# Will this change to a Trainium2 kernel pass its check?

The kernel runs 3 model parts in a row (nomic, lumina, bloom560) on the 8 cores of one Trainium2 chip. It is written with Tile and Bass and kept as a source tree under src/, which a build step joins into one file. The check builds it, runs it in the instruction-level simulator with the race detector on, and compares the outputs with a reference. The source before the change passes.

## The change

~~~diff
--- a/src/lumina/ffn.py
+++ b/src/lumina/ffn.py
@@ -43,12 +43,13 @@
         k.free[bank] = act.do([done], nc.scalar.copy, part[:, :, o : o + 2, :].rearrange("p r o j -> p o r j"), src)
         next(side, None)
     k.t[f"l_hid_free{q % 2}"] = done
-def rows(k, q, by_pe=False):
+def rows(k, q, pe_bank=None):
     nc, pe, act, dve = k.nc, k.pe, k.act, k.dve
-    parts, yT, x = k.at(f"l_sum{q}"), k.at("l_yT"), k.at("l_res")[:, :, 32 * q : 32 * q + 32]
-    if by_pe:
-        total = k.bank(3)[:, 0:384]
-        pe.wait(k.free[3])
+    parts, yT, x = k.at(f"l_sum{q}"), k.at(f"l_yT{q % 2}"), k.at("l_res")[:, :, 32 * q : 32 * q + 32]
+    bank = pe_bank or 3
+    if pe_bank:
+        total = k.bank(bank)[:, 0:384]
+        pe.wait(k.free[bank])
         for r in range(8):
             inst = nc.tensor.matmul(total, k.ident, parts[:, r, :], start=r == 0, stop=r == 7)
         done = pe.tick(inst)
@@ -62,16 +63,17 @@
             done = dve.do([dve.now], nc.vector.tensor_tensor, s[:, n, :], s[:, n, :], s[:, m, :], ADD)
             yield
     gate = mod(k, 5).unsqueeze(2).to_broadcast([128, KB, 32])
-    k.free[3] = done = dve.do([done, k.free[3]], nc.vector.tensor_tensor, k.at("l_y")[:], total.rearrange("p (b j) -> p b j", b=KB), gate, MUL)
+    k.free[bank] = done = dve.do([done, k.free[bank], k.t.get("l_y")], nc.vector.tensor_tensor, k.at("l_y")[:], total.rearrange("p (b j) -> p b j", b=KB), gate, MUL)
     yield
-    ready = dve.do([done], nc.vector.tensor_tensor, yT[:], k.at("l_y")[:], x, ADD)
+    ready = k.t["l_y"] = dve.do([done, k.t.get(f"l_yT{q % 2}")], nc.vector.tensor_tensor, yT[:], k.at("l_y")[:], x, ADD)
     yield
     for half in range(2):
         yield
-        ps = k.bank(3, BF)[0:32, 0:768]
-        pe.wait(ready, k.free[3])
+        ps = k.bank(bank, BF)[0:32, 0:768]
+        pe.wait(ready, k.free[bank])
         for i in range(6):
             inst = nc.tensor.transpose(ps[:, 128 * i : 128 * i + 128], yT[:, 6 * half + i, :], k.ident)
         lane, copy = (act, nc.scalar.copy) if half else (dve, nc.vector.tensor_copy)
-        ready = k.free[3] = lane.do([pe.tick(inst)], copy, k.at(f"l_rows{q}")[:, 768 * half : 768 * half + 768], ps)
+        k.t[f"l_yT{q % 2}"] = pe.tick(inst)
+        ready = k.free[bank] = lane.do([k.t[f"l_yT{q % 2}"]], copy, k.at(f"l_rows{q}")[:, 768 * half : 768 * half + 768], ps)
 
--- a/src/lumina/plan.py
+++ b/src/lumina/plan.py
@@ -25,7 +25,7 @@
     over = {**pack(tail["l_tanh0"].at, ("l_mT", (128, KB, OWN), BF), ("l_sq", (128, KB, OWN), BF)), **pack(tail["l_h0"].at, ("l_xb", (128, KB, OWN), BF))}
     assert tail["l_hid1"].end <= attn["b_keys"].at and tail["l_res"].end <= at
     down = pack(attn["b_keys"].at, *((f"l_part{i}", (128, 8, KB, 32), BF) for i in range(2)))
-    last = pack(tail["l_c"].at, ("l_y", (128, KB, 32), F32), ("l_yT", (128, KB, 32), BF))
+    last = pack(tail["l_c"].at, ("l_y", (128, KB, 32), F32), ("l_yT0", (128, KB, 32), BF), ("l_yT1", (128, KB, 32), BF))
     sums = pack(tail["l_hid1"].end, ("l_s", (128, 4, KB * 32), F32))
     return {**front, **attn, **tail, **over, **down, **last, **sums}
 def loads_mod(ins):
--- a/src/schedule.py
+++ b/src/schedule.py
@@ -105,7 +105,7 @@
     ex.send("sum2", flat(k.at("l_part0")))
     ex.send_to_first({"y1_0": k.at("l_rows0")[:]})
     with section(k, "lumina_ffn3"):
-        side = both(l_ffn.rows(k, 1), after(12, l_ffn.rows(k, 2)), after(9, b_ffn.steps(k)))
+        side = both(l_ffn.rows(k, 1), after(9, b_ffn.steps(k)))
         l_ffn.hidden(k, 3, side)
         l_ffn.down(k, 3, side)
     ex.send("sum3", flat(k.at("l_part1")))
@@ -113,11 +113,11 @@
         for _ in side:
             pass
     ex.send("b_parts", k.at("b_part")[:])
-    ex.send_to_first({f"y1_{q}": k.at(f"l_rows{q}")[:] for q in (1, 2)}, lambda: [store_y1(k, ex, q) for q in range(3)])
+    ex.send_to_first({"y1_1": k.at("l_rows1")[:]}, lambda: [store_y1(k, ex, q) for q in range(2)])
     with section(k, "lumina_rows3"):
-        for _ in l_ffn.rows(k, 3, by_pe=True):
+        for _ in both(l_ffn.rows(k, 2, 2), l_ffn.rows(k, 3, 3)):
             pass
-    ex.send_to_first({"y1_3": k.at("l_rows3")[:]}, lambda: store_y1(k, ex, 3))
+    ex.send_to_first({f"y1_{q}": k.at(f"l_rows{q}")[:] for q in (2, 3)}, lambda: [store_y1(k, ex, q) for q in (2, 3)])
     with section(k, "bloom_final"):
         final.run(k)
     k.nc.scalar.dma_start(k.outs[2][:, :], k.at("b_y2")[:])
~~~

## Review

The diff changes rows in src/lumina/ffn.py: a bank argument, two l_yT tiles and new waits on l_y. Which banks do hidden and down use, and what do the unchanged lines of rows wait on?

~~~text
$ cat -n src/lumina/ffn.py | sed -n '1,78p'
1	from src.common.names import ADD, BF, MUL, TANH
2	from src.lumina.config import FB, KB
3	from src.lumina.mod import mod
4	def take(k):
5	    units = {n: [k.stream.take(f"l_{n}", *([None] if n == "down" else [])) for _ in range(3)] for n in ("gate", "up", "down")}
6	    k.t["l_units"] = units
7	    k.t["l_gate"], k.t["l_up"] = (lambda b, f, n=n: units[n][b // 4][:, b % 4, f * 128 : f * 128 + 128] for n in ("gate", "up"))
8	    k.t["l_down"] = lambda b, o: units["down"][o // 4][:, b, o % 4 * 128 : o % 4 * 128 + 128]
9	def hidden(k, q, side):
10	    nc, pe, act, dve = k.nc, k.pe, k.act, k.dve
11	    x, hid = k.at(f"l_h2_{q}")[:].rearrange("p r (b j) -> p b r j", b=KB), k.at(f"l_hid{q % 2}")
12	    act_free = k.t.get(f"l_hid_free{q % 2}")
13	    for f in range(FB):
14	        i = f % 2
15	        banks, done = (4 + i, 6 + i), []
16	        tanh, silu = k.at(f"l_tanh{i}"), k.at(f"l_silu{i}")
17	        for bank, w in zip(banks, (k.t["l_gate"], k.t["l_up"])):
18	            ps = k.bank(bank)[:, 0:256]
19	            pe.wait(k.free[bank])
20	            for b in range(KB):
21	                inst = nc.tensor.matmul(ps, w(b, f), x[:, b], start=b == 0, stop=b == KB - 1)
22	            done.append(pe.tick(inst))
23	            if bank == banks[0]:
24	                t = act.do([done[0], k.t.get(f"l_tanh{i}")], nc.scalar.activation, tanh[:], ps, TANH, scale=0.5)
25	                s = k.free[bank] = k.t[f"l_tanh{i}"] = dve.do([t], nc.vector.scalar_tensor_tensor, silu[:], tanh[:], 1.0, ps, ADD, MUL)
26	            next(side, None)
27	        if (q, f) == (3, FB - 1):
28	            for unit in k.t["l_units"]["gate"] + k.t["l_units"]["up"]:
29	                k.stream.release(unit, done[1])
30	        k.free[banks[1]] = k.t["l_hid"] = dve.do([s, done[1], act_free], nc.vector.scalar_tensor_tensor, hid[:, f, :], silu[:], 0.5, ps, MUL, MUL)
31	def down(k, q, side):
32	    nc, pe, act = k.nc, k.pe, k.act
33	    part, hid = k.at(f"l_part{q % 2}"), k.at(f"l_hid{q % 2}")
34	    pe.wait(k.t["l_hid"], *(unit.ready for unit in k.t["l_units"]["down"]))
35	    for o in range(0, KB, 2):
36	        bank = 4 + o // 2 % 4
37	        pe.wait(k.free[bank])
38	        for i in range(2):
39	            for b in range(FB):
40	                inst = nc.tensor.matmul(k.bank(bank)[:, 256 * i : 256 * i + 256], k.t["l_down"](b, o + i), hid[:, b, :], start=b == 0, stop=b == FB - 1)
41	        done = pe.tick(inst)
42	        src = k.bank(bank).rearrange("p (o r j) -> p o r j", o=2, r=8)
43	        k.free[bank] = act.do([done], nc.scalar.copy, part[:, :, o : o + 2, :].rearrange("p r o j -> p o r j"), src)
44	        next(side, None)
45	    k.t[f"l_hid_free{q % 2}"] = done
46	def rows(k, q, by_pe=False):
47	    nc, pe, act, dve = k.nc, k.pe, k.act, k.dve
48	    parts, yT, x = k.at(f"l_sum{q}"), k.at("l_yT"), k.at("l_res")[:, :, 32 * q : 32 * q + 32]
49	    if by_pe:
50	        total = k.bank(3)[:, 0:384]
51	        pe.wait(k.free[3])
52	        for r in range(8):
53	            inst = nc.tensor.matmul(total, k.ident, parts[:, r, :], start=r == 0, stop=r == 7)
54	        done = pe.tick(inst)
55	    else:
56	        s = k.at("l_s")
57	        total = s[:, 0, :]
58	        for n in range(4):
59	            dve.do([], nc.vector.tensor_tensor, s[:, n, :], parts[:, n, :], parts[:, n + 4, :], ADD)
60	            yield
61	        for n, m in ((0, 2), (1, 3), (0, 1)):
62	            done = dve.do([dve.now], nc.vector.tensor_tensor, s[:, n, :], s[:, n, :], s[:, m, :], ADD)
63	            yield
64	    gate = mod(k, 5).unsqueeze(2).to_broadcast([128, KB, 32])
65	    k.free[3] = done = dve.do([done, k.free[3]], nc.vector.tensor_tensor, k.at("l_y")[:], total.rearrange("p (b j) -> p b j", b=KB), gate, MUL)
66	    yield
67	    ready = dve.do([done], nc.vector.tensor_tensor, yT[:], k.at("l_y")[:], x, ADD)
68	    yield
69	    for half in range(2):
70	        yield
71	        ps = k.bank(3, BF)[0:32, 0:768]
72	        pe.wait(ready, k.free[3])
73	        for i in range(6):
74	            inst = nc.tensor.transpose(ps[:, 128 * i : 128 * i + 128], yT[:, 6 * half + i, :], k.ident)
75	        lane, copy = (act, nc.scalar.copy) if half else (dve, nc.vector.tensor_copy)
76	        ready = k.free[3] = lane.do([pe.tick(inst)], copy, k.at(f"l_rows{q}")[:, 768 * half : 768 * half + 768], ps)
~~~

hidden and down take banks 4 to 7 (lines 14-15, 35-36); rows takes bank 3, and l_y is one tile, with a yield between its write (line 65) and its read (line 67). From the schedule hunk: what surrounds lumina_ffn3 and lumina_rows3, and what is placed ahead of them?

~~~text
$ cat -n src/schedule.py | sed -n '62,125p'
62	        setup.constants(k)
63	        cache.load(k)
64	        l_attend.run(k)
65	    ex.send("l_mix", k.at("l_mix")[:])
66	    with section(k, "lumina_oproj"):
67	        setup.run(k, 1)
68	        l_oproj.run(k)
69	    for q in range(4):
70	        with section(k, f"lumina_h{q}"):
71	            l_oproj.quarter(k, q)
72	        ex.send(f"h2_{q}", k.at(f"l_h{q}")[:].rearrange("p b j -> p (b j)"))
73	    ex.send("x16", k.at("b_x16")[:].rearrange("p b t -> p (b t)"))
74	    with section(k, "bloom_keys"):
75	        cache.keys(k, range(8, 16), 2, act_only=True)
76	        warm(k, 4, 8)
77	def after(n, side):
78	    for _ in range(n):
79	        yield
80	    yield from side
81	def both(*sides):
82	    while [side for side in sides if next(side, side) is not side]:
83	        yield
84	def lumina_ffn_and_bloom(k, ex):
85	    with section(k, "lumina_ffn0"):
86	        l_ffn.take(k)
87	        side = first.steps(k)
88	        l_ffn.hidden(k, 0, side)
89	        l_ffn.down(k, 0, side)
90	    ex.send("b_part0", k.at("b_part0")[:].rearrange("p b t -> p (b t)"))
91	    ex.send("sum0", flat(k.at("l_part0")))
92	    side = after(8, b_attend.steps(k))
93	    with section(k, "lumina_ffn1"):
94	        l_ffn.hidden(k, 1, side)
95	        l_ffn.down(k, 1, side)
96	    ex.send("sum1", flat(k.at("l_part1")))
97	    ex.next_group()
98	    with section(k, "lumina_ffn2"):
99	        rows = l_ffn.rows(k, 0)
100	        l_ffn.hidden(k, 2, both(side, rows))
101	        l_ffn.down(k, 2, both(side, rows))
102	        for _ in both(side, rows):
103	            pass
104	    ex.send("b_mix", k.at("b_mix")[:])
105	    ex.send("sum2", flat(k.at("l_part0")))
106	    ex.send_to_first({"y1_0": k.at("l_rows0")[:]})
107	    with section(k, "lumina_ffn3"):
108	        side = both(l_ffn.rows(k, 1), after(12, l_ffn.rows(k, 2)), after(9, b_ffn.steps(k)))
109	        l_ffn.hidden(k, 3, side)
110	        l_ffn.down(k, 3, side)
111	    ex.send("sum3", flat(k.at("l_part1")))
112	    with section(k, "bloom_parts"):
113	        for _ in side:
114	            pass
115	    ex.send("b_parts", k.at("b_part")[:])
116	    ex.send_to_first({f"y1_{q}": k.at(f"l_rows{q}")[:] for q in (1, 2)}, lambda: [store_y1(k, ex, q) for q in range(3)])
117	    with section(k, "lumina_rows3"):
118	        for _ in l_ffn.rows(k, 3, by_pe=True):
119	            pass
120	    ex.send_to_first({"y1_3": k.at("l_rows3")[:]}, lambda: store_y1(k, ex, 3))
121	    with section(k, "bloom_final"):
122	        final.run(k)
123	    k.nc.scalar.dma_start(k.outs[2][:, :], k.at("b_y2")[:])
124	    for q in range(4):
125	        k.nc.scalar.dma_start(quarter(k, q)[0], k.at(f"l_rows{q}")[:])
~~~

Lines 81-83 step each side of both once per round, so rows(2) writes l_y, then rows(3) writes l_y, before rows(2) reads it. Hazards: that overwrite; its order on dve; banks 2 and 3; l_yT bytes; send_to_first grouping; l_sum lifetimes. Where are the lane methods do, tick and wait, and k.at, bank and free defined?

~~~text
$ grep -rnE 'def (do|tick|wait|now|at|bank|send|send_to_first|next_group|store_y1|warm|flat|section)\b|free = |self\.free|k\.free =|l_yT|"l_y"|"l_c"|f"l_rows|"l_s"' src
src/schedule.py:116:    ex.send_to_first({f"y1_{q}": k.at(f"l_rows{q}")[:] for q in (1, 2)}, lambda: [store_y1(k, ex, q) for q in range(3)])
src/schedule.py:125:        k.nc.scalar.dma_start(quarter(k, q)[0], k.at(f"l_rows{q}")[:])
src/schedule.py:126:def flat(part):
src/schedule.py:130:def store_y1(k, ex, q):
src/common/warm.py:1:def warm(k, bank, n):
src/common/section.py:3:def section(k, name):
src/common/arena.py:25:        self.bank_free = [None] * 8
src/common/arena.py:26:    def at(self, name):
src/common/arena.py:32:    def bank(self, i, dtype=F32, n=1):
src/common/core.py:16:        self.at, self.bank, self.free = self.arena.at, self.arena.bank, self.arena.bank_free
src/common/stream.py:15:        self.free = [(i, None) for i in range(slots)]
src/common/stream.py:28:            slots = [s for s in self.free if i < self.late or s[0] in self.kept]
src/common/stream.py:31:            self.free.remove(slots[0])
src/common/stream.py:49:        self.free.append((self.slot[unit.number], ticket))
src/common/lanes.py:5:    def tick(self, inst):
src/common/lanes.py:9:    def wait(self, *tickets):
src/common/lanes.py:15:    def do(self, tickets, call, *args, **kw):
src/common/lanes.py:19:    def now(self):
src/common/lanes.py:24:    def tick(self, inst):
src/common/swiglu.py:9:        self.done, self.tanh_free, self.silu_free = {}, {}, {}
src/common/attn.py:8:        self.bank, self.free = k.bank, k.free
src/common/attn.py:12:        self.maxed, self.exped, self.pt_free, self.negm_free = {}, {}, {}, {}
src/common/attn.py:23:                pe.wait(self.free[bank])
src/common/attn.py:26:                self.free[bank] = dve.tick(self.nc.vector.tensor_reduce(part[:, t - t0, j : j + 1], self.bank(bank)[:, 0:w], X, MAX))
src/common/attn.py:35:        pe.wait(self.free[bank], self.maxed[i])
src/common/attn.py:40:        self.free[bank] = self.rows = act.tick(self.nc.scalar.copy(self.b["qT"][64:65, h, t0 * 128 : t1 * 128], self.bank(bank)[64:65, 0 : (t1 - t0) * 128]))
src/common/attn.py:47:        pe.wait(self.free[bank])
src/common/attn.py:50:        self.exped[i] = self.free[bank] = act.tick(self.nc.scalar.activation(self.b["pT"][i % 2][:, b, 0:w], self.bank(bank)[:, 0:w], EXP, scale=0.125))
src/common/attn.py:56:        pe.wait(self.free[bank], self.exped[i])
src/common/attn.py:67:        self.free[bank] = dve.tick(self.nc.vector.tensor_tensor(self.b["mix"][:, t0:t1, h * 64 : h * 64 + 64], out[:, :, 0:64], recip[:, 0:n].unsqueeze(2).to_broadcast([128, n, 64]), MUL))
src/common/plan.py:28:    rows = {f"l_rows{q}": Buffer(recv2[n].at, [32, 1536], BF) for q, n in ((1, "l_mix"), (2, "b_px"), (3, "b_x16s"))}
src/common/linear.py:8:    def at(self, b, col):
src/common/exchange.py:19:    def next_group(self):
src/common/exchange.py:25:    def send(self, name, src):
src/common/exchange.py:30:    def send_to_first(self, sources, store=None):
src/lumina/plan.py:22:        heads, ("l_res", (128, KB, OWN), F32), *((f"l_h{q}", (128, KB, 32), BF) for q in range(4)), ("l_c", (128, KB, OWN), F32),
src/lumina/plan.py:28:    last = pack(tail["l_c"].at, ("l_y", (128, KB, 32), F32), ("l_yT", (128, KB, 32), BF))
src/lumina/plan.py:29:    sums = pack(tail["l_hid1"].end, ("l_s", (128, 4, KB * 32), F32))
src/lumina/ffn.py:12:    act_free = k.t.get(f"l_hid_free{q % 2}")
src/lumina/ffn.py:48:    parts, yT, x = k.at(f"l_sum{q}"), k.at("l_yT"), k.at("l_res")[:, :, 32 * q : 32 * q + 32]
(46 lines in all)
~~~

The grep puts do, tick, wait and now in src/common/lanes.py (lines 5-24), at and bank in arena.py, the sends in exchange.py, and l_rows2 on a receive buffer in common/plan.py line 28. What does do wait on, and does it order two dve instructions that pass no ticket of each other?

~~~text
$ cat -n src/common/lanes.py | sed -n '1,45p'
1	class Lane:
2	    def __init__(self, tc, engine, name):
3	        self.engine, self.name = engine, name
4	        self.sem, self.count, self.seen = tc.alloc_semaphore(name), 0, {}
5	    def tick(self, inst):
6	        inst.then_inc(self.sem, 1)
7	        self.count += 1
8	        return self, self.count
9	    def wait(self, *tickets):
10	        for ticket in tickets:
11	            source, count = ticket or (self, 0)
12	            if self.seen.get(source.name, 0) < count:
13	                self.engine.wait_ge(source.sem, count)
14	                self.seen[source.name] = count
15	    def do(self, tickets, call, *args, **kw):
16	        self.wait(*tickets)
17	        return self.tick(call(*args, **kw))
18	    @property
19	    def now(self):
20	        return self, self.count
21	class Load:
22	    def __init__(self, tc, name):
23	        self.sem, self.name, self.count = tc.alloc_semaphore(name), name, 0
24	    def tick(self, inst):
25	        inst.then_inc(self.sem, 16)
26	        self.count += 16
27	        return self, self.count
~~~

The grep of src/ pointed to src/common/exchange.py lines 19, 25 and 30 for next_group, send and send_to_first, whose grouping the schedule hunk changes. How do the names y1_1, y1_2 and y1_3 map to counts, waits and receive buffers?

~~~text
$ cat -n src/common/exchange.py | sed -n '1,70p'
1	from contextlib import ExitStack
2	from concourse.libnrt import PhysicalAddress, get_dma_mask_from_physical, logical_to_physical_core_id
3	from concourse.mybir import EngineType
4	CORES = 8
5	ARMS = 256
6	ALL = [list(range(CORES))]
7	GATHER, SCATTER = ("R p c -> S p R c", "repeat"), ("R p s f -> s p R f", "rearrange")
8	FIRST = ("to core 0", None)
9	GROUPS = (
10	    {"mod": ("l_mod", GATHER), "n_mix": ("n_recv", SCATTER), "z": ("l_zs", GATHER), "y0": ("y0_rows", FIRST)},
11	    {"l_mix": ("l_recv", SCATTER), "x16": ("b_x16s", GATHER), **{f"h2_{q}": (f"l_h2_{q}", GATHER) for q in range(4)},
12	     "b_part0": ("b_px", GATHER), "sum0": ("l_sum0", SCATTER), "sum1": ("l_sum1", SCATTER)},
13	    {"b_mix": ("b_every", GATHER), "b_parts": ("b_parts", GATHER), "sum2": ("l_sum2", SCATTER), "sum3": ("l_sum3", SCATTER),
14	     **{f"y1_{q}": (f"y1_rows{q}", FIRST) for q in range(4)}},
15	)
16	class Exchange:
17	    def __init__(self, k, dram):
18	        self.k, self.dram, self.stack, self.group = k, dram, ExitStack(), -1
19	    def next_group(self):
20	        self.stack.close()
21	        self.group += 1
22	        self.transfers = GROUPS[self.group]
23	        self.outs = {name: self.dram[buf][:, :] if buf in self.dram else self.k.at(buf)[:] for name, (buf, _) in self.transfers.items()}
24	        self.cc = self.stack.enter_context(self.k.tc.collective(replica_groups=ALL, shared_outs=list(self.outs.values()), sems=len(self.outs)))
25	    def send(self, name, src):
26	        pattern, form = self.transfers[name][1]
27	        out, sem = self._out_and_sem(name)
28	        inc = self.cc.remote_dma_broadcast_einops(out, src, remote_sem=sem, **{form: pattern})
29	        self.cc.wait_inc(sem, inc, acquire=[out])
30	    def send_to_first(self, sources, store=None):
31	        for arm in self.k.tc.SwitchCoreId([EngineType.Pool, EngineType.SP], n=ARMS):
32	            rank = arm.logical % CORES
33	            for name, src in sources.items():
34	                (out, sem), n, to = self._out_and_sem(name), src.shape[0], _address(arm, 0)
35	                if rank == 0:
36	                    self.cc.wait_inc(sem, sum(_mask(arm, r).bit_count() for r in range(1, CORES)), acquire=[out])
37	                else:
38	                    self.cc.remote_dma(out[n * rank : n * rank + n, :], src, remote_sem=sem, pid=to.pnc, routing_id=to.rid, dma_engine_mask=_mask(arm, rank))
39	            if rank == 0 and store:
40	                store()
41	    def _out_and_sem(self, name):
42	        return self.outs[name], self.cc.sems[list(self.transfers).index(name)]
43	    def close(self):
44	        self.stack.close()
45	def _physical(arm, rank):
46	    return logical_to_physical_core_id(arm.logical - arm.logical % CORES + rank, int(arm) // 128)
47	def _address(arm, rank):
48	    return PhysicalAddress.from_phys(_physical(arm, rank))
49	def _mask(arm, rank):
50	    return get_dma_mask_from_physical(_physical(arm, rank), _physical(arm, 0))
~~~

lanes.py lines 9-17: do waits on the tickets it is given and nothing more, so rows(3)'s l_y write waits on neither the write nor the read of rows(2). exchange.py lines 30-40 wait per name on its own semaphore. How does arena.py place tiles and banks?

~~~text
$ cat -n src/common/arena.py | sed -n '1,50p'
1	from src.common.names import BF, F32
2	SLAB = 212_736
3	BYTES = {BF: 2, F32: 4}
4	class Buffer:
5	    def __init__(self, at, shape, dtype):
6	        self.at, self.shape, self.dtype = at, shape, dtype
7	        n = BYTES[dtype]
8	        for s in shape[1:]:
9	            n *= s
10	        self.end = at + (n + 31) // 32 * 32
11	def pack(at, *rows):
12	    out = {}
13	    for name, shape, dtype in rows:
14	        out[name] = Buffer(at, list(shape), dtype)
15	        at = out[name].end
16	    assert at <= SLAB, f"{name} ends at {at}"
17	    return out
18	def end(plan):
19	    return max(b.end for b in plan.values())
20	class Arena:
21	    def __init__(self, nc, base, plan):
22	        self.nc, self.base, self.plan = nc, base, plan
23	        self.tensors, self.used = {}, {}
24	        self.psum = [nc.alloc_psum_tensor(f"banks{i}", [128, 1024], F32) for i in range(0, 8, 2)]
25	        self.bank_free = [None] * 8
26	    def at(self, name):
27	        if name not in self.tensors:
28	            b = self.plan[name]
29	            self.tensors[name] = self.nc.alloc_sbuf_tensor_at(name, b.shape, b.dtype, offset=self.base + b.at)
30	        self.used[name] = self.tensors[name]
31	        return self.used[name]
32	    def bank(self, i, dtype=F32, n=1):
33	        self.used[f"banks{i // 2}"] = self.psum[i // 2]
34	        ap = self.psum[i // 2][:, i % 2 * 512 : (i % 2 + n) * 512]
35	        return ap if dtype == F32 else ap.bitcast(dtype)
~~~

That dve code passes a same-engine ticket at ffn.py lines 62 and 67 leaves open whether the race detector takes two instructions of one engine as ordered by their place in the queue. Which docs lines speak of the race detector or of order within one engine?

~~~text
$ grep -rnE '[Rr]ace|same engine|same-engine|in.order|program order|pipelin' docs
(library or docs, not printed)
~~~

arena.py lines 24-35: fixed SBUF offsets and bare PSUM tensors, and at returns one tensor per name, so lines 26-35 hold no wait. The docs grep did not show same-engine order. Which lines state how the race detector treats two instructions of one engine?

~~~text
$ grep -rnE 'race detect|RaceDetect|detect_race|[Ss]ame.engine .*(race|order|semaphore|wait|pipeline|RAW|WAW)|(race|RAW|WAW|hazard).* same engine' docs/trainium-docs/programming-models
(library or docs, not printed)
~~~

01-bass.md line 203 says that waits within one engine are often needed because the pipelines are deep; it does not say what the simulator reports, and 02-tile.md line 85 concerns pools. For the unwaited dve read of l_y: which library lines define the race check and its treatment of one engine?

~~~text
$ grep -rnE '[Rr]ace.{0,120}(same engine|same-engine|engine|pipelin|in order|in-order)|(same engine|same-engine|in-order).{0,120}[Rr]ac(e|y)\b|class .*Race|vector.?clock' lib/concourse
(library or docs, not printed)
~~~

The grep pointed to lib/concourse/race_detector.pyi lines 41-112 for the race classes and RaceDetector; it did not show the rule for one engine. This look reads that stub from RaceDetector on: does it track an instruction's end apart from its start on the engine, so that a later dve instruction must wait for an earlier one?

~~~text
$ cat -n lib/concourse/race_detector.pyi | sed -n '85,164p'
(library or docs, not printed)
~~~

The stub lines 112-164 showed the DMA and core-barrier methods but not the one-engine rule. The line-65 write by rows(3) and the line-67 read by rows(2) stand on dve with no ticket between them. Which library lines say whether an earlier instruction of the same engine counts as finished?

~~~text
$ grep -rnE 'engine_clock|[Ss]ame.engine.{0,100}(finish|complet|overlap|drain|pipelin|semaphore)|(earlier|previous) instruction.{0,60}(engine).{0,80}(finish|complet|overlap|drain)|own engine.{0,60}(wait|sem)' lib/concourse
(library or docs, not printed)
~~~

The last grep showed a name for an engine clock in race_detector.pyi line 183 but not the one-engine rule. 01-bass.md line 203, found earlier, speaks of waits within one engine. Does the page around it say that an engine's later instruction may start before its earlier one has written, and that such a pair needs a semaphore?

~~~text
$ cat -n docs/trainium-docs/programming-models/01-bass.md | sed -n '165,228p'
(library or docs, not printed)
~~~

01-bass.md lines 198-206 ask for waits across engines where data depends on them and say that waits within one engine are often required, without giving the detector's exact rule. The unwaited dve overwrite of l_y is shown by ffn.py, schedule.py and lanes.py. Still open are other users of bank 2, the bytes of l_yT1 and the l_sum lifetimes. Does the run report the l_y overlap as a data race?

## Verdict

1. The change runs rows(2) and rows(3) under both in lumina_rows3, with banks 2 and 3 and tiles l_yT0 and l_yT1, but with one l_y.
2. Before, rows(3) followed the drained side of lines 113-114, so rows(2) had already read l_y. Now both (schedule.py 81-83) steps rows(2), then rows(3), in each round. The first yield of a PE-summed rows follows the l_y multiply (ffn.py 65-66); the read of l_y is in the next step (67).
3. The dve order is therefore: multiply(2) writes l_y, multiply(3) writes l_y, add(2) reads l_y, add(3) reads l_y.
4. The new guard fails: k.t["l_y"] is set at the add, so multiply(3) sees the ticket of rows(1), not that of rows(2). Its other tickets are its PE sum and bank 3. Of the two multiplies, add(2) waits for multiply(2) only. Lane.do (lanes.py 9-17) adds no wait, and arena.py 26-31 returns one l_y.
5. Thus the write over multiply(2) and the read after multiply(3) have no semaphore between them. 01-bass.md says that waits within one engine are often required, so the detector likely reports a data race; if it did not, rows(2) would carry the product of rows(3) and the values would be wrong.
6. exchange.py 30-40 waits per name, so the regrouped sends share no count. Open, and weighed below l_y: other users of bank 2, the bytes of l_yT1, the lifetimes of l_sum2 and l_rows2.

Forecast: data race.

## The check

~~~text
tile_stack_nomic_lumina_bloom560.py: 45 modules, 1607 lines
E   concourse.bass_interp.WorkerRaceCondition: Worker process crashed during simulation: 1 (exit code 1), 2 (exit code 1), 3 (exit code 1), 4 (exit code 1), 5 (exit code 1), 6 (exit code 1), 7 (exit code 1), 8 (exit code 1)
E   Worker 1 raised bass_rust.RaceCondition: Single-core race (core 0)
E   WRITE(timed_kernel/l_y_5445) without proper synchronization with prior op WRITE(timed_kernel/l_y_5445) which is DVE instruction #464, but this WRITE is only synchronized with DVE instructions through #463.
E   Prior Instruction I-6657 : DVE TensorTensor wait:S[mark]>=18 out=[dt.float32@timed_kernel/l_y_5445_set:[[384, 128], [1, 384]]] in=[dt.float32@banks2_set:[[1024, 128], [1, 384]], dt.float32@timed_kernel/l_mod_96_set+60:[[72, 128], [1, 12], [0, 32]]] op=AluOpType.mult  update:S[dve]++1 layer=timed_kernel
E   Current Instruction I-6667 : DVE TensorTensor wait:S[pe]>=523 out=[dt.float32@timed_kernel/l_y_5445_set:[[384, 128], [1, 384]]] in=[dt.float32@banks2_set+512:[[1024, 128], [1, 384]], dt.float32@timed_kernel/l_mod_96_set+60:[[72, 128], [1, 12], [0, 32]]] op=AluOpType.mult  update:S[dve]++1 layer=timed_kernel
E   Prior WRITE AP: PhysicalAccessPattern(ap=[[384, 128], [1, 384]], offset=0, dtype=dt.float32, dynamic_ap_info=None, memref='timed_kernel/l_y_5445', memsetref='timed_kernel/l_y_5445_set', shape_register=None, bass_ap=None)
E   Current WRITE AP: PhysicalAccessPattern(ap=[[384, 128], [1, 384]], offset=0, dtype=dt.float32, dynamic_ap_info=None, memref='timed_kernel/l_y_5445', memsetref='timed_kernel/l_y_5445_set', shape_register=None, bass_ap=None)
E   Shadow view of prior WRITE:1979
E   Shadow view of current WRITE:1979
E   Prior Instruction Traceback:
E     File "test_sim_stack_nomic_lumina_bloom560.py", line 1161, in test_tile_stack_nomic_lumina_bloom560
E       _rtest()
E     File "test_sim_stack_nomic_lumina_bloom560.py", line 867, in test_tile_stack_nomic_lumina_bloom560
E       _ret = tile_stack_nomic_lumina_bloom560_kernel(tc, ins, outs)
E     File "src/main.py:8, in tile_stack_nomic_lumina_bloom560_kernel
E       schedule__run(tc, ins, outs)
E     File "src/schedule.py:153, in schedule__run
E       schedule__lumina_ffn_and_bloom(k, ex)
E     File "src/schedule.py:118, in schedule__lumina_ffn_and_bloom
E       for _ in schedule__both(lumina_ffn__rows(k, 2, 2), lumina_ffn__rows(k, 3, 3)):
E     File "src/schedule.py:82, in schedule__both
E       while [side for side in sides if next(side, side) is not side]:
E     File "src/lumina/ffn.py:66, in lumina_ffn__rows
E       k.free[bank] = done = dve.do([done, k.free[bank], k.t.get("l_y")], nc.vector.tensor_tensor, k.at("l_y")[:], total.rearrange("p (b j) -> p b j", b=lumina_config__KB), gate, common_names__MUL)
E     File "src/common/lanes.py:17, in do
E       return self.tick(call(*args, **kw))
E   Current Instruction Traceback:
E     File "test_sim_stack_nomic_lumina_bloom560.py", line 1161, in test_tile_stack_nomic_lumina_bloom560
E       _rtest()
E     File "test_sim_stack_nomic_lumina_bloom560.py", line 867, in test_tile_stack_nomic_lumina_bloom560
E       _ret = tile_stack_nomic_lumina_bloom560_kernel(tc, ins, outs)
E     File "src/main.py:8, in tile_stack_nomic_lumina_bloom560_kernel
E       schedule__run(tc, ins, outs)
E     File "src/schedule.py:153, in schedule__run
E       schedule__lumina_ffn_and_bloom(k, ex)
E     File "src/schedule.py:118, in schedule__lumina_ffn_and_bloom
E       for _ in schedule__both(lumina_ffn__rows(k, 2, 2), lumina_ffn__rows(k, 3, 3)):
E     File "src/schedule.py:82, in schedule__both
E       while [side for side in sides if next(side, side) is not side]:
E     File "src/lumina/ffn.py:66, in lumina_ffn__rows
...
E     File "src/common/lanes.py:17, in do
E       return self.tick(call(*args, **kw))
E   caused by RuntimeError: in instruction I-6667: OpDebugInfo(OpDebugInfoData { op_name: None, tensorizer_id: None, filename: Some("tile_stack_nomic_lumina_bloom560.py"), lineno: Some(63), bass_funcname: Some("common_lanes__Lane.do"), kernel_name: Some("test_tile_stack_nomic_lumina_bloom560:timed_kernel"), 
E   (The other workers' errors are in this exception's `raised`, and on stderr.)
1 failed
~~~

## Finding the cause

The run raised a RaceCondition: l_y is written by the bank-3 multiply I-6667 with no wait on the bank-2 multiply I-6657, both from ffn.py line 66 under both. A second l_y tile would separate them. How many bytes does l_c hold, and what lies where the pack of l_y, l_yT0 and l_yT1 would grow?

~~~text
$ cat -n src/lumina/plan.py | sed -n '1,45p'
1	from src.common.arena import end, pack
2	from src.common.names import BF, F32
3	from src.common.stream import matrix
4	from src.lumina.config import KB, KT, OWN
5	def persist(at):
6	    return pack(
7	        at, ("l_cond", (128, 2, 12), F32), ("l_c12", (128, 12), BF), ("l_own", (128, 9), F32), ("l_mod", (128, 8, 9), F32), ("l_scale", (128, 2, 12), F32),
8	        ("l_shift", (128, 12), BF), ("l_xT", (128, 6, OWN), BF), ("l_ln", (128, OWN), F32), ("l_r", (128, OWN), F32),
9	    )
10	def folded(at):
11	    return pack(at, ("l_w", (128, 6, 576), BF), ("l_wt", (128, 576), F32), ("l_bias", (128, 576), BF), ("l_ones", (128, 128), BF))
12	def work(heads, at):
13	    front = pack(
14	        at, ("l_c6", (128, 6, OWN), F32), ("l_sq6", (128, 6, OWN), BF), ("l_z", (128, 6, OWN), BF),
15	        ("l_cos", (128, KT, 32), BF), ("l_sin", (128, KT, 32), BF), ("l_gain", (128, 2, 64), BF), ("l_tabs", (128, 2, 2, KT, 64), BF),
16	        *((f"l_{n}{i}", s, t) for i in range(2) for n, s, t in (
17	            ("raw", (128, 6, 64), BF), ("ra", (128, 6, 64), BF), ("rb", (128, 6, 64), BF), ("rot", (128, 6, 64), BF),
18	            ("sqh", (128, 6, 64), BF), ("ss", (128, 6), F32), ("lnh", (128, 6), F32), ("rs", (128, 6), F32))),
19	    )
20	    attn = pack(at, ("l_pT0", (128, KT, 512), BF), ("l_pT1", (128, KT, 512), BF), ("b_keys", (128, 16, 2, 4, 64), BF))
21	    tail = pack(
22	        heads, ("l_res", (128, KB, OWN), F32), *((f"l_h{q}", (128, KB, 32), BF) for q in range(4)), ("l_c", (128, KB, OWN), F32),
23	        *((f"l_{n}{i}", (128, 256), F32) for i in range(2) for n in ("tanh", "silu")), *((f"l_hid{i}", (128, 4, 256), BF) for i in range(2)),
24	    )
25	    over = {**pack(tail["l_tanh0"].at, ("l_mT", (128, KB, OWN), BF), ("l_sq", (128, KB, OWN), BF)), **pack(tail["l_h0"].at, ("l_xb", (128, KB, OWN), BF))}
26	    assert tail["l_hid1"].end <= attn["b_keys"].at and tail["l_res"].end <= at
27	    down = pack(attn["b_keys"].at, *((f"l_part{i}", (128, 8, KB, 32), BF) for i in range(2)))
28	    last = pack(tail["l_c"].at, ("l_y", (128, KB, 32), F32), ("l_yT0", (128, KB, 32), BF), ("l_yT1", (128, KB, 32), BF))
29	    sums = pack(tail["l_hid1"].end, ("l_s", (128, 4, KB * 32), F32))
30	    return {**front, **attn, **tail, **over, **down, **last, **sums}
31	def loads_mod(ins):
32	    w = ins["lumina_w_mod"]
33	    return [("l_wmod", (128, 4, 384), [(0, w[u * 512 : u * 512 + 512, c * 384 : c * 384 + 384])]) for c in range(3) for u in range(3)]
34	def loads(ins):
35	    qkv = []
36	    for u in range(4):
37	        rows = slice(u * 384, u * 384 + 384)
38	        qkv.append(("l_qkv", (128, 3, 576), [(192 * i, ins[f"lumina_w_{n}"][rows, :]) for i, n in enumerate("kqv")]))
39	    ffn = [unit for n in ("gate", "up", "down") for unit in matrix(f"l_{n}", ins[f"lumina_w_{n}"], 4, 512)]
40	    return qkv, matrix("l_o", ins["lumina_w_o"], 4, 512), ffn
~~~

lumina/plan.py line 22 gives l_c KB by OWN F32 and line 28 packs from its start; the l_y group is three tiles of 32 columns, so a second l_y likely fits once OWN is known. rows(2) now runs later: where do l_sum2, l_rows2 and the other receive buffers lie, and who shares their bytes?

~~~text
$ cat -n src/common/plan.py | sed -n '1,60p'
1	from src.bloom import plan as bloom
2	from src.common.arena import SLAB, Buffer, end, pack
3	from src.common.names import BF, F32
4	from src.lumina import plan as lumina
5	from src.nomic import plan as nomic
6	SLOTS, KEPT = 28, range(10, 21)
7	def whole():
8	    const = pack(0, ("ident", (128, 128), BF), ("ones", (128, 128), BF), ("rows", (128, 128), BF), ("table", (128, 128), F32), ("eps", (128, 2), F32))
9	    kept = lumina.persist(end(const))
10	    folded = lumina.folded(end(kept))
11	    over = pack(end(kept), ("l_sum0", (128, 8, 384), BF), ("l_rows0", (32, 1536), BF))
12	    recv1 = pack(end(folded), ("l_zs", (128, 8, 768), BF), ("n_recv", (96, 8, 160), BF))
13	    recv2 = pack(
14	        end(folded), ("b_x16s", (128, 8, 128), F32), ("b_px", (128, 8, 128), F32), ("b_every", (128, 8, 16), BF), ("l_mix", (128, 8, 192), BF), ("b_parts", (128, 8, 128), F32),
15	    )
16	    heads = pack(
17	        max(end(recv1), end(recv2)), ("qT", (128, 3, 1024), BF), ("kT", (128, 3, 1280), BF), ("v", (128, 10, 3, 65), BF),
18	        *((f"{n}{i}", s, t) for i in range(2) for n, s, t in (("part", (128, 4, 3), F32), ("negm", (128, 4), BF), ("recip", (128, 4), F32))),
19	    )
20	    ring = pack(SLAB - SLOTS * 4096, *((f"ring{i}", (128, 2048), BF) for i in range(SLOTS)))
21	    first = nomic.work(end(heads))
22	    second = lumina.work(heads["qT"].at, end(heads))
23	    low = bloom.persist(end(second))
24	    third = {**bloom.work(end(low))}
25	    sum1 = pack(end(third), ("l_sum1", (128, 8, 384), BF))
26	    h = pack(ring[f"ring{KEPT.stop}"].at, ("l_recv", (128, 8, 192), BF), *((f"l_h2_{q}", (128, 8, 384), BF) for q in range(4)))
27	    n_w = {"n_w": Buffer(folded["l_w"].at, [128, 3, 6, 192], BF)}
28	    rows = {f"l_rows{q}": Buffer(recv2[n].at, [32, 1536], BF) for q, n in ((1, "l_mix"), (2, "b_px"), (3, "b_x16s"))}
29	    late = {f"l_sum{q}": Buffer(h[f"l_h2_{q - 2}"].at, [128, 8, 384], BF) for q in (2, 3)}
30	    assert end(over) <= end(folded) and end(first) <= ring["ring0"].at and end(h) <= SLAB
31	    assert end(sum1) <= ring[f"ring{KEPT.start}"].at, f"{end(sum1)} past slot {KEPT.start} at {ring[f'ring{KEPT.start}'].at}"
32	    parts = [const, kept, folded, over, recv1, recv2, heads, first, second, low, third, sum1, ring, h, late, n_w, rows]
33	    out = {name: b for part in parts for name, b in part.items()}
34	    assert sum(map(len, parts)) == len(out), "two buffers of one name"
35	    return out
36	def loads(ins):
37	    n_o, n_ffn = nomic.loads(ins)
38	    l_qkv, l_o, l_ffn = lumina.loads(ins)
39	    return lumina.loads_mod(ins) + n_o + n_ffn[:18] + l_qkv + n_ffn[18:], l_o + l_ffn + bloom.loads(ins)
~~~

l_sum2 and l_sum3 lie on l_h2_0 and l_h2_1 (line 29), and l_rows2 on b_px (line 28), apart from each other; OWN was not shown there. Bank 2 is still open: which lines of src/ use banks with waits on k.free, and where is OWN set?

~~~text
$ grep -rnE 'k\.bank\(|k\.free\[|b\(2|bank=|OWN =|KB.*=.*12|OWN, |"l_y|"l_c"|f"l_y' src
src/bloom/first.py:9:    ps = [k.bank(i)[:, 0:64].rearrange("p (f t) -> p f t", f=FB) for i in range(2)]
src/bloom/first.py:11:        pe.wait(k.free[i])
src/bloom/first.py:20:    silu = k.free[0] = dve.do([tanh], nc.vector.scalar_tensor_tensor, s, t, 1.0, ps[0], ADD, MUL)
src/bloom/first.py:21:    hid = k.free[1] = dve.do([silu], nc.vector.scalar_tensor_tensor, k.at("b_hid")[:], s, 0.5, ps[1], MUL, MUL)
src/bloom/first.py:23:    out = k.bank(2)[:, 0:128].rearrange("p (b t) -> p b t", b=KB)
src/bloom/first.py:24:    pe.wait(hid, k.free[2], *(unit.ready for unit in k.t["l_units"]["down"][:2]))
src/bloom/first.py:30:    k.free[2] = dve.do([pe.tick(inst)], nc.vector.tensor_copy, k.at("b_part0")[:], out)
src/bloom/config.py:17:KB = D // 128
src/bloom/final.py:9:    ps = k.bank(0, BF)[0:16, 0:1024]
src/bloom/final.py:10:    pe.wait(done, k.free[0])
src/bloom/final.py:13:    k.free[0] = dve.do([pe.tick(inst)], nc.vector.tensor_copy, k.at("b_y2")[:], ps)
src/bloom/setup.py:16:    ps = k.bank(bank)[0:32, 0:1]
src/bloom/setup.py:17:    done = pe.do([picked, k.t["b_small"], k.free[bank]], nc.tensor.matmul, ps, sel[:], k.at("b_slope")[:], start=True, stop=True)
src/bloom/setup.py:18:    k.free[bank] = done = dve.do([done], nc.vector.tensor_scalar, neg[:], ps, -1.0, None, MUL)
src/bloom/ffn.py:6:    ps = k.bank(bank)[:, 0 : nb * 16].rearrange("p (b t) -> p b t", b=nb)
src/bloom/ffn.py:7:    k.pe.wait(k.free[bank], *ready)
src/bloom/ffn.py:25:    k.free[0] = done = dve.do([done], nc.vector.tensor_tensor, x1[:], y, k.at("b_x")[:], ADD)
src/bloom/ffn.py:36:    k.free[1] = done = dve.do([done], nc.vector.tensor_tensor, pre, u, k.vec("bloom560_b_up").unsqueeze(2).to_broadcast([128, 4, 16]), ADD)
src/bloom/ffn.py:48:    k.free[0] = k.dve.do([done], k.nc.vector.tensor_copy, k.at("b_part")[:].rearrange("p (b t) -> p b t", b=KB), y)
src/bloom/cache.py:17:        ps = k.bank(at, BF)[:, 0:512].rearrange("p (j c) -> p j c", j=4)
src/bloom/cache.py:18:        pe.wait(k.free[at], k.t["b_keys"])
src/bloom/cache.py:24:        k.free[at] = lane.do([done], copy, k.at("b_kT")[:, b, :, :], ps)
src/bloom/attend.py:8:    acc = k.bank(0)[:, 0:32].rearrange("p (n t) -> p n t", n=2)
src/bloom/attend.py:9:    pe.wait(hT, k.free[0])
src/bloom/attend.py:19:    k.t["b_q"] = k.free[0] = dve.do([], nc.vector.tensor_scalar, k.at("b_kn")[:], acc[:, 1, :], k.vec("bloom560_b_k"), None, ADD)
src/bloom/attend.py:21:    acc = k.bank(1)[0:32, 0:128]
src/bloom/attend.py:22:    pe.do([k.free[1], k.t["b_small"], wide], nc.tensor.matmul, acc, k.ones[0:1, 0:32], k.at("b_bv")[:], start=True, stop=False)
src/bloom/attend.py:27:    k.t["b_vn"] = k.free[1] = act.do([done], nc.scalar.copy, k.at("b_vn")[:], acc)
src/bloom/attend.py:31:    s, sn = k.bank(2)[0:32, :], k.bank(1)[0:32, 0:1]
src/bloom/attend.py:32:    pe.wait(k.t["b_q"], k.free[2], k.free[1])
src/bloom/attend.py:42:    k.free[2] = k.free[1] = done = dve.do([], nc.vector.tensor_scalar, sc[:, 512:513], sn, 0.125, None, MUL)
src/bloom/attend.py:52:    tp = k.bank(0, BF)[:, 0:128].rearrange("p (j r) -> p j r", j=4)
src/bloom/attend.py:53:    pe.wait(k.t["b_pn"], k.free[0])
src/bloom/attend.py:56:    k.free[0] = turned = act.do([pe.tick(inst)], nc.scalar.copy, pT[:], tp)
src/bloom/attend.py:60:    o = k.bank(1)[:, 0:32]
src/bloom/attend.py:61:    pe.do([diag, k.t["b_vn"], k.free[1]], nc.tensor.matmul, o, k.at("b_vn")[:], k.at("b_diag")[:], start=True, stop=False, skip_group_check=True)
src/bloom/attend.py:71:        k.free[1] = dve.do([], nc.vector.tensor_copy, k.at("b_mix")[rows, :], o[rows, h::2])
src/common/norm.py:7:        self.sum, self.var = (k.bank(b)[:, 0:width] for b in banks)
src/common/norm.py:10:        k.pe.wait(ticket, k.free[self.banks[0]] if b == 0 else None)
src/common/norm.py:21:        k.free[self.banks[0]] = self.centered[b]
(122 lines in all)
~~~

Among the bank 2 users before rows(2) are first.py 23-30 and attend.py 31-42, each setting k.free[2], which rows(2) waits on. OWN was not shown; l_res is sliced to 32q+32 for q up to 3. Who reads and writes l_c, the bytes that a second l_y would take, and what is OWN?

~~~text
$ grep -rnE 'l_c"|\bOWN\b|l_ctr|"l_sq"|"l_mT"|"l_xb"|\bl_y\b' src/lumina
src/lumina/config.py:17:OWN = 128
src/lumina/plan.py:4:from src.lumina.config import KB, KT, OWN
src/lumina/plan.py:8:        ("l_shift", (128, 12), BF), ("l_xT", (128, 6, OWN), BF), ("l_ln", (128, OWN), F32), ("l_r", (128, OWN), F32),
src/lumina/plan.py:14:        at, ("l_c6", (128, 6, OWN), F32), ("l_sq6", (128, 6, OWN), BF), ("l_z", (128, 6, OWN), BF),
src/lumina/plan.py:22:        heads, ("l_res", (128, KB, OWN), F32), *((f"l_h{q}", (128, KB, 32), BF) for q in range(4)), ("l_c", (128, KB, OWN), F32),
src/lumina/plan.py:25:    over = {**pack(tail["l_tanh0"].at, ("l_mT", (128, KB, OWN), BF), ("l_sq", (128, KB, OWN), BF)), **pack(tail["l_h0"].at, ("l_xb", (128, KB, OWN), BF))}
src/lumina/plan.py:28:    last = pack(tail["l_c"].at, ("l_y", (128, KB, 32), F32), ("l_yT0", (128, KB, 32), BF), ("l_yT1", (128, KB, 32), BF))
src/lumina/ffn.py:66:    k.free[bank] = done = dve.do([done, k.free[bank], k.t.get("l_y")], nc.vector.tensor_tensor, k.at("l_y")[:], total.rearrange("p (b j) -> p b j", b=KB), gate, MUL)
src/lumina/ffn.py:68:    ready = k.t["l_y"] = dve.do([done, k.t.get(f"l_yT{q % 2}")], nc.vector.tensor_tensor, yT[:], k.at("l_y")[:], x, ADD)
src/lumina/oproj.py:6:from src.lumina.config import EPS, KB, OWN
src/lumina/oproj.py:11:    k.t["l_mT"] = {}
src/lumina/oproj.py:21:        k.free[g] = k.t["l_mT"][g] = lane.tick(copy(k.at("l_mT")[:, 4 * g : 4 * g + 4, :].rearrange("p b c -> p (b c)"), ps))
src/lumina/oproj.py:27:    x, xT, xb, mT = k.at("l_res"), k.at("l_xT"), k.at("l_xb"), k.at("l_mT")
src/lumina/oproj.py:29:    norm = Norm(k, x, k.at("l_c"), k.at("l_sq"), k.at("l_ln")[:], k.at("l_r")[:], KB, OWN, 3, EPS, (6, 7))
src/lumina/oproj.py:30:    pe.wait(*k.t["l_mT"].values())
src/lumina/oproj.py:36:        done = pe.tick(project(k, k.bank(b)[:, 0:OWN], w, o % 4 * 128, lambda i: mT[:, i, :], KB))
src/lumina/oproj.py:41:        ready = k.free[b] = dve.do([done], nc.vector.scalar_tensor_tensor, x[:, o, :], k.bank(b)[:, 0:OWN], gate[:, o : o + 1], xT[:, o % 6, :], MUL, ADD)
src/lumina/oproj.py:50:    c = k.at("l_c")[:, :, cols]
src/lumina/z.py:3:from src.lumina.config import EPS, OWN
src/lumina/z.py:8:    norm = Norm(k, xT, k.at("l_c6"), k.at("l_sq6"), k.at("l_ln")[:], k.at("l_r")[:], 6, OWN, 3, EPS, (0, 1))
src/lumina/z.py:16:        dve.tick(nc.vector.tensor_tensor(k.at("l_z")[:, b : b + 3, :], norm.c[:, b : b + 3, :], norm.r.unsqueeze(1).to_broadcast([128, 3, OWN]), MUL))
~~~

config.py line 17 gives OWN 128. KB is 12 from the 2 by 6 blocks of ffn.py and 384 columns over 32, so l_c holds 12 x 128 x 4 = 6144 bytes per partition. In oproj.py, lines 29 and 50 reach l_c: on which engines, and behind which waits, are its last readers and writers?

~~~text
$ cat -n src/lumina/oproj.py | sed -n '24,66p'
24	    keys(k, range(8), 2)
25	    warm(k, 4, 4)
26	    transpose_mix(k)
27	    x, xT, xb, mT = k.at("l_res"), k.at("l_xT"), k.at("l_xb"), k.at("l_mT")
28	    w, gate = Weights(k, "l_o", 3, 4, 512), mod(k, 2)
29	    norm = Norm(k, x, k.at("l_c"), k.at("l_sq"), k.at("l_ln")[:], k.at("l_r")[:], KB, OWN, 3, EPS, (6, 7))
30	    pe.wait(*k.t["l_mT"].values())
31	    for o in range(KB):
32	        if o % 4 == 0:
33	            w.take()
34	        b = o % 2
35	        pe.wait(k.free[b])
36	        done = pe.tick(project(k, k.bank(b)[:, 0:OWN], w, o % 4 * 128, lambda i: mT[:, i, :], KB))
37	        if o % 4 == 3:
38	            w.release(done)
39	        if o:
40	            norm.add(o - 1, xb[:, o - 1, :], cast)
41	        ready = k.free[b] = dve.do([done], nc.vector.scalar_tensor_tensor, x[:, o, :], k.bank(b)[:, 0:OWN], gate[:, o : o + 1], xT[:, o % 6, :], MUL, ADD)
42	        cast = act.do([ready], nc.scalar.copy, xb[:, o, :], x[:, o, :])
43	    norm.add(KB - 1, xb[:, KB - 1, :], cast)
44	    norm.center(ready)
45	    k.act.do([], nc.scalar.copy, k.at("b_x16")[:], x[:, 0:8, 0:16])
46	    k.t["l_r"] = norm.rstd()
47	def quarter(k, q):
48	    nc, dve = k.nc, k.dve
49	    cols, spread = slice(32 * q, 32 * q + 32), lambda ap: ap.unsqueeze(2).to_broadcast([128, KB, 32])
50	    c = k.at("l_c")[:, :, cols]
51	    done = dve.do([k.t["l_r"]], nc.vector.tensor_tensor, c, c, k.at("l_r")[:, cols].unsqueeze(1).to_broadcast([128, KB, 32]), MUL)
52	    done = dve.do([done], nc.vector.tensor_tensor, c, c, spread(k.at("l_scale")[:, 1, :]), MUL)
53	    dve.do([done], nc.vector.tensor_tensor, k.at(f"l_h{q}")[:], c, spread(mod(k, 3)), ADD)
~~~

oproj.py lines 51-53 and norm.center touch l_c, and dve line 53 is the last of the lines read; the multiplies of rows(0) and rows(1) wait on newer dve tickets, so the second l_y may lie there. The regrouped sends are left: what does store_y1 do for the rows in lines 116 and 120?

~~~text
$ cat -n src/schedule.py | sed -n '104,160p'
104	    ex.send("b_mix", k.at("b_mix")[:])
105	    ex.send("sum2", flat(k.at("l_part0")))
106	    ex.send_to_first({"y1_0": k.at("l_rows0")[:]})
107	    with section(k, "lumina_ffn3"):
108	        side = both(l_ffn.rows(k, 1), after(9, b_ffn.steps(k)))
109	        l_ffn.hidden(k, 3, side)
110	        l_ffn.down(k, 3, side)
111	    ex.send("sum3", flat(k.at("l_part1")))
112	    with section(k, "bloom_parts"):
113	        for _ in side:
114	            pass
115	    ex.send("b_parts", k.at("b_part")[:])
116	    ex.send_to_first({"y1_1": k.at("l_rows1")[:]}, lambda: [store_y1(k, ex, q) for q in range(2)])
117	    with section(k, "lumina_rows3"):
118	        for _ in both(l_ffn.rows(k, 2, 2), l_ffn.rows(k, 3, 3)):
119	            pass
120	    ex.send_to_first({f"y1_{q}": k.at(f"l_rows{q}")[:] for q in (2, 3)}, lambda: [store_y1(k, ex, q) for q in (2, 3)])
121	    with section(k, "bloom_final"):
122	        final.run(k)
123	    k.nc.scalar.dma_start(k.outs[2][:, :], k.at("b_y2")[:])
124	    for q in range(4):
125	        k.nc.scalar.dma_start(quarter(k, q)[0], k.at(f"l_rows{q}")[:])
126	def flat(part):
127	    return part[:].rearrange("p r b j -> p r (b j)")
128	def quarter(k, q):
129	    return k.outs[1][:, :].rearrange("(h r j) c -> h r j c", h=2, r=8)[q // 2, :, q % 2 * 32 : q % 2 * 32 + 32, :]
130	def store_y1(k, ex, q):
131	    k.nc.sync.dma_start(quarter(k, q)[1:], ex.outs[f"y1_{q}"].rearrange("(r j) c -> r j c", r=8)[1:])
132	def store_own_y0(k):
133	    out, y0 = k.outs[0], k.at("n_y0")
134	    for h in range(2):
135	        k.nc.scalar.dma_start(out[256 + 512 * h : 320 + 512 * h, :], y0[0:64, h, :])
136	        k.nc.scalar.dma_start(out[128 * h : 128 * h + 16, :], y0[64:80, h, :])
137	def store_y0(k, ex):
138	    rows, out = ex.outs["y0"].rearrange("(r j) (h c) -> r j h c", r=8, h=2), k.outs[0]
139	    for h in range(2):
140	        k.nc.sync.dma_start(out[320 + 512 * h : 768 + 512 * h, :].rearrange("(r j) c -> r j c", r=7), rows[1:, 0:64, h, :])
141	        k.nc.sync.dma_start(out[128 * h + 16 : 128 * h + 128, :].rearrange("(r j) c -> r j c", r=7), rows[1:, 64:80, h, :])
142	def run(tc, ins, outs):
143	    nc = tc.nc
144	    base = (nc.sbuf_base + 31) // 32 * 32
145	    dram = {name: nc.dram_tensor(name, [n, 1536], BF) for name, n in (("y0_rows", 640), *((f"y1_rows{q}", 256) for q in range(4)))}
146	    with nc.sbuf_tensor("slab", [128, SLAB // 2], BF), tc.manual_schedule():
147	        k = Core(tc, ins, outs, base, whole())
148	        k.stream.add(*loads(ins))
149	        ex = Exchange(k, dram)
150	        ex.next_group()
151	        nomic(k, ex)
152	        lumina(k, ex)
153	        lumina_ffn_and_bloom(k, ex)
154	        ex.close()
~~~

store_y1 (lines 130-131) issues one dma_start on the sync queue per q, and lines 116 and 120 cover q 0 to 3 once each; these lines add no wait on the dve path. The cause is l_y alone among what was read. Does a second l_y, chosen by q % 2 with its own ticket, let the check pass?

The message names two WRITEs of l_y: I-6657, reading bank 2, is DVE instruction 464, and I-6667, reading bank 3, is synchronized with DVE only through 463. Both come from ffn.py line 66. schedule.py line 118 of the change runs rows(2) and rows(3) under both, which steps each once per round. rows(2) writes l_y and yields at line 67 of the changed file; rows(3) then writes l_y before line 68 of rows(2) has read it. The ticket k.t["l_y"] is set at line 68, so rows(3) still finds the ticket of rows(1). The change doubled l_yT but left l_y single. The cure is l_y0 and l_y1: the four tiles take 2 x 1536 + 2 x 768 = 4608 bytes of the 6144 of l_c.

~~~diff
--- a/src/lumina/ffn.py
+++ b/src/lumina/ffn.py
@@ -63,9 +63,10 @@
             done = dve.do([dve.now], nc.vector.tensor_tensor, s[:, n, :], s[:, n, :], s[:, m, :], ADD)
             yield
     gate = mod(k, 5).unsqueeze(2).to_broadcast([128, KB, 32])
-    k.free[bank] = done = dve.do([done, k.free[bank], k.t.get("l_y")], nc.vector.tensor_tensor, k.at("l_y")[:], total.rearrange("p (b j) -> p b j", b=KB), gate, MUL)
+    y = f"l_y{q % 2}"
+    k.free[bank] = done = dve.do([done, k.free[bank], k.t.get(y)], nc.vector.tensor_tensor, k.at(y)[:], total.rearrange("p (b j) -> p b j", b=KB), gate, MUL)
     yield
-    ready = k.t["l_y"] = dve.do([done, k.t.get(f"l_yT{q % 2}")], nc.vector.tensor_tensor, yT[:], k.at("l_y")[:], x, ADD)
+    ready = k.t[y] = dve.do([done, k.t.get(f"l_yT{q % 2}")], nc.vector.tensor_tensor, yT[:], k.at(y)[:], x, ADD)
     yield
     for half in range(2):
         yield
--- a/src/lumina/plan.py
+++ b/src/lumina/plan.py
@@ -25,7 +25,7 @@
     over = {**pack(tail["l_tanh0"].at, ("l_mT", (128, KB, OWN), BF), ("l_sq", (128, KB, OWN), BF)), **pack(tail["l_h0"].at, ("l_xb", (128, KB, OWN), BF))}
     assert tail["l_hid1"].end <= attn["b_keys"].at and tail["l_res"].end <= at
     down = pack(attn["b_keys"].at, *((f"l_part{i}", (128, 8, KB, 32), BF) for i in range(2)))
-    last = pack(tail["l_c"].at, ("l_y", (128, KB, 32), F32), ("l_yT0", (128, KB, 32), BF), ("l_yT1", (128, KB, 32), BF))
+    last = pack(tail["l_c"].at, *((f"l_y{i}", (128, KB, 32), F32) for i in range(2)), *((f"l_yT{i}", (128, KB, 32), BF) for i in range(2)))
     sums = pack(tail["l_hid1"].end, ("l_s", (128, 4, KB * 32), F32))
     return {**front, **attn, **tail, **over, **down, **last, **sums}
 def loads_mod(ins):
~~~

The check likely passes: rows(2) and rows(3) write separate l_y tiles, each reuse waits for the last read of its own tile, and the tiles end inside l_c. If another fault remains, it likely concerns bank 2 or the later use of l_sum2.

~~~text
tile_stack_nomic_lumina_bloom560.py: 45 modules, 1608 lines
Relative error of output 0 in the simulator: 3.198e-03
Relative error of output 1 in the simulator: 3.839e-03
Relative error of output 2 in the simulator: 5.312e-03
1 passed
~~~

The fix was run again with one part left out at a time (lines of the changed kernel):
- src/lumina/ffn.py:66: needed; without it: E   KeyError: 'l_y'
- src/lumina/ffn.py:68: needed; without it: E   KeyError: 'l_y'
- src/lumina/plan.py:28: needed; without it: E   KeyError: 'l_y0'

## Why

In the changed schedule.py, line 118 runs rows(2) and rows(3) under both, which steps each once per round. In src/lumina/ffn.py the two calls multiply into the single tile l_y, and each yields before the add that reads it. The ticket k.t["l_y"] is set at that add, so the multiply of rows(3) waits for neither the multiply nor the add of rows(2). The run raised a RaceCondition: the second WRITE of l_y was synchronized with DVE through #463, while the first was #464. With l_y0 and l_y1, each with its own ticket, the check passed; the runs do not isolate the split from the tickets.

In the simulated runs of the change and of the fix, the check passed where no other rows call wrote a call's y tile between its multiply and its add, and failed where one did.

Read before the verdict: src/lumina/ffn.py:1-78, src/schedule.py:62-125, src/common/lanes.py:1-45, src/common/exchange.py:1-70, src/common/arena.py:1-50, lib/concourse/race_detector.pyi:85-164, docs/trainium-docs/programming-models/01-bass.md:165-228.
